# Will this change to a Trainium2 kernel pass its check?

The kernel runs 3 model parts in a row (olmo, olmoed, whisper) on the 8 cores of one Trainium2 chip. It is written with Tile and Bass and kept as a source tree under src/, which a build step joins into one file. The check builds it, runs it in the instruction-level simulator with the race detector on, and compares the outputs with a reference. The source before the change passes.

## The change

~~~diff
--- a/src/whisper/cross_kv.py
+++ b/src/whisper/cross_kv.py
@@ -22,43 +22,44 @@
             self.fill.emit(1)
         if self.tiles == t + 1:
             self.fill.flush()
-    def frames(self, half):
-        return slice(384 * half, 384 * half + 384)
+    def frames(self, part, parts):
+        n = KEYS // parts
+        return slice(n * part, n * (part + 1))
     def mem_tiles(self, t, half):
         k = self.k
-        at = f"k{(2 * t + half) % 3}" if t < 3 else f"S{t % 2}{'ab'[half]}"
+        at = f"k{(2 * t + half) % 3}" if t < 2 else f"S{t % 2}{'ab'[half]}"
         ps = k.bank(at, [128, 5, 128], BF, "memT_ps")
         transposes(k, ps, [k.mem_raw[t][:, 5 * half + i::KT] for i in range(5)])
         self.fill.flush()
         [copy] = copies(k, "DA"[half] if self.n_T >= PLAN["e0"] else "A")
         self.n_T += 1
         self.fill.later(copy, self.memT[:, 5 * half:5 * half + 5, 128 * t:128 * t + 128], ps[:])
-    def keys(self, half, i):
-        k, nc, frames = self.k, self.k.nc, self.frames(half)
+    def keys(self, third, i):
+        k, nc, frames = self.k, self.k.nc, self.frames(third, 3)
         if i == 0:
             self.fill.flush()
-            self.kp = [k.bank((("k0", "k1"), ("k2", "k1"))[half][p], name="k_ps") for p in range(2)]
+            self.kp = [k.bank((("k0", "k1"), ("k2", "k1"), ("k0", "k1"))[third][p], name="k_ps") for p in range(2)]
         for p, ps in enumerate(self.kp):
             weight = k.w_ck[:, i, 128 * p:128 * p + 128]
-            nc.tensor.matmul(ps[:, 0:384], weight, self.memT[:, i, frames], start=(i == 0), stop=(i == KT - 1))
+            nc.tensor.matmul(ps[:, 0:256], weight, self.memT[:, i, frames], start=(i == 0), stop=(i == KT - 1))
         if i == KT - 1:
-            if half == 0:
+            if third == 0:
                 vbias_columns(k, "t0")
             for p, ps in enumerate(self.kp):
-                self.fill.later(nc.scalar.activation, self.KTp[:, p, frames], ps[:, 0:384], AF.Identity, bias=k.vb[:, p:p + 1])
+                self.fill.later(nc.scalar.activation, self.KTp[:, p, frames], ps[:, 0:256], AF.Identity, bias=k.vb[:, p:p + 1])
     def last_head_keys(self, first, _):
         k, nc = self.k, self.k.nc
         if first == 0:
             self.k4 = k.bank("k0", name="k4_ps")
         for i in (first, first + 1):
             for half in range(2):
-                out, frames = self.k4[64 * half:64 * half + 64, 0:384], self.memT[:, i, self.frames(half)]
+                out, frames = self.k4[64 * half:64 * half + 64, 0:384], self.memT[:, i, self.frames(half, 2)]
                 nc.tensor.matmul(out, k.w_ck[:, i, 256:320], frames, start=(i == 0), stop=(i == KT - 1))
         if first == KT - 2:
             self.keys_done = True
             for half in range(2):
                 rows = slice(64 * half, 64 * half + 64)
-                dst = self.KTp[64:128, 2, self.frames(half)]
+                dst = self.KTp[64:128, 2, self.frames(half, 2)]
                 self.fill.later(nc.scalar.activation, dst, self.k4[rows, 0:384], AF.Identity, bias=k.vb[rows, 2:3])
     def values(self, t, part):
         k = self.k
--- a/src/whisper/loads.py
+++ b/src/whisper/loads.py
@@ -17,10 +17,11 @@
 def first_loads(k):
     k.maps("mem_raw")
     rows = row_parts(k, "b_k", "b_v", "b_q", "b_o", "b_cq", "b_co", "b_down")
-    return [audio(k, (0, 1), PLAN["piece"]), audio(k, (2, 3), PLAN["piece"]), Load(*gb_parts(k, "a"), *gb_parts(k, "cm"), *rows, *vbias_parts(k))]
+    first = [audio(k, (0, 1), PLAN["piece"]), weight(k, "w_ck", PLAN["piece"])]
+    return [*first, Load(*gb_parts(k, "a"), *gb_parts(k, "cm"), *rows, *vbias_parts(k))]
 def input_loads(k):
-    names = ("w_k", "w_v", "w_q", "w_ck")
-    return [*(weight(k, n) for n in names), audio(k, (4, 5)), Load(*out_parts(k, "w_o"))]
+    qkv = [weight(k, n) for n in ("w_k", "w_v", "w_q")]
+    return [*qkv, audio(k, (2, 3)), audio(k, (4, 5)), Load(*out_parts(k, "w_o"))]
 def query_loads(k):
     return [weight(k, "w_cq", PLAN["piece"])]
 def value_weight_loads(k):
--- a/src/whisper/plan.py
+++ b/src/whisper/plan.py
@@ -30,12 +30,12 @@
     reuse={"mixA": "mix", "down0": "mix", "x2": "x1", "rows": "x1", "down1": "mixB", "rows1": "outputs"},
 )
 PLAN = {
-    "ln_a": 8, "warm_a": 2, "qkvw": 4, "e3w": 14, "e4w": 17, "e5w": 2, "ln_m": 4,
-    "e0": 8, "e1": 10, "e2": 19, "ln_c": 1, "cq": 1, "per_pair": 2,
+    "ln_a": 5, "warm_a": 2, "qkvw": 4, "e3w": 14, "e4w": 17, "e5w": 2, "ln_m": 4,
+    "e0": 4, "keys": 10, "e1": 10, "e2": 23, "ln_c": 0, "cq": 1, "per_pair": 2,
     "rescale_at": 3,
     "piece": 1280,
-    "kv_order": "T00 T01 T10 T11 T20 T21 T30 T31 K00 T40 K01 T41 K02 K03 T50 K04 T51 K05 K06 K07 K08 K09 "
-                "K10 K11 K12 K13 K14 K15 K16 K17 K18 K19 H0 H2 H4 H6 H8 "
+    "kv_order": "T00 T01 T10 T11 K00 K01 K02 K03 K04 K05 K06 K07 K08 K09 T20 T21 T30 T31 T40 T41 T50 T51 "
+                "K10 K11 K12 K13 K14 K15 K16 K17 K18 K19 K20 K21 K22 K23 K24 K25 K26 K27 K28 K29 H0 H2 H4 H6 H8 "
                 "V00 V01 V10 V11 V20 V21 V30 V31 V40 V41 V50 V51",
     "v_evac": "AAADDD",
 }
--- a/src/whisper/stages.py
+++ b/src/whisper/stages.py
@@ -29,7 +29,8 @@
 def start(k):
     k.fill.emit(PLAN["e0"])
     k.fill.flush()
-    k.gb_a = gain_bias_evac(k, "a", gain_bias_rows(k, "a", "k0"), k.nc.scalar.copy)[0]
+    k.gb_a = gain_bias_evac(k, "a", gain_bias_rows(k, "a", "k2"), k.nc.scalar.copy)[0]
+    k.fill.emit(PLAN["keys"])
 def first_norm(k, arrived):
     keep_warm_behind(k, PLAN["ln_a"], "S1", arrived)
     hT = ln_input(k)
~~~

## Review

The diff changes src/whisper/cross_kv.py: keys now run in thirds, and mem_tiles changes its bank choice at t < 2. Which banks, tiles and fill operations does the file use, and how does it read the kv_order string?

~~~text
$ cat -n src/whisper/cross_kv.py | sed -n '1,80p'
1	from src.common.isa import AF, BF
2	from src.common.order import apart
3	from src.common.products import contract, copies, transposes
4	from src.whisper.config import GH, KEYS, KT
5	from src.whisper.plan import PLAN
6	from src.whisper.vectors import vbias_columns
7	class CrossKV:
8	    def __init__(self, k):
9	        self.k, self.fill, self.n, self.n_T, self.keys_done, self.tiles = k, k.fill, 0, 0, False, 0
10	        self.memT = k.tile("memT", [128, KT, KEYS], area="later", at=44)
11	        self.KTp = k.tile("KTp", [128, 3, KEYS], area="later", at=59)
12	        k.nc.gpsimd.memset(self.KTp[0:64, 2, :], 0.0)
13	        unit = {"T": self.mem_tiles, "K": self.keys, "H": self.last_head_keys, "V": self.values}
14	        for what in PLAN["kv_order"].split():
15	            self.fill.add(unit[what[0]], int(what[1]), int(what[2:] or 0))
16	    def need_keys(self):
17	        while not self.keys_done:
18	            self.fill.emit(1)
19	        self.fill.flush()
20	    def need_values(self, t):
21	        while self.tiles <= t:
22	            self.fill.emit(1)
23	        if self.tiles == t + 1:
24	            self.fill.flush()
25	    def frames(self, half):
26	        return slice(384 * half, 384 * half + 384)
27	    def mem_tiles(self, t, half):
28	        k = self.k
29	        at = f"k{(2 * t + half) % 3}" if t < 3 else f"S{t % 2}{'ab'[half]}"
30	        ps = k.bank(at, [128, 5, 128], BF, "memT_ps")
31	        transposes(k, ps, [k.mem_raw[t][:, 5 * half + i::KT] for i in range(5)])
32	        self.fill.flush()
33	        [copy] = copies(k, "DA"[half] if self.n_T >= PLAN["e0"] else "A")
34	        self.n_T += 1
35	        self.fill.later(copy, self.memT[:, 5 * half:5 * half + 5, 128 * t:128 * t + 128], ps[:])
36	    def keys(self, half, i):
37	        k, nc, frames = self.k, self.k.nc, self.frames(half)
38	        if i == 0:
39	            self.fill.flush()
40	            self.kp = [k.bank((("k0", "k1"), ("k2", "k1"))[half][p], name="k_ps") for p in range(2)]
41	        for p, ps in enumerate(self.kp):
42	            weight = k.w_ck[:, i, 128 * p:128 * p + 128]
43	            nc.tensor.matmul(ps[:, 0:384], weight, self.memT[:, i, frames], start=(i == 0), stop=(i == KT - 1))
44	        if i == KT - 1:
45	            if half == 0:
46	                vbias_columns(k, "t0")
47	            for p, ps in enumerate(self.kp):
48	                self.fill.later(nc.scalar.activation, self.KTp[:, p, frames], ps[:, 0:384], AF.Identity, bias=k.vb[:, p:p + 1])
49	    def last_head_keys(self, first, _):
50	        k, nc = self.k, self.k.nc
51	        if first == 0:
52	            self.k4 = k.bank("k0", name="k4_ps")
53	        for i in (first, first + 1):
54	            for half in range(2):
55	                out, frames = self.k4[64 * half:64 * half + 64, 0:384], self.memT[:, i, self.frames(half)]
56	                nc.tensor.matmul(out, k.w_ck[:, i, 256:320], frames, start=(i == 0), stop=(i == KT - 1))
57	        if first == KT - 2:
58	            self.keys_done = True
59	            for half in range(2):
60	                rows = slice(64 * half, 64 * half + 64)
61	                dst = self.KTp[64:128, 2, self.frames(half)]
62	                self.fill.later(nc.scalar.activation, dst, self.k4[rows, 0:384], AF.Identity, bias=k.vb[rows, 2:3])
63	    def values(self, t, part):
64	        k = self.k
65	        if part == 0:
66	            self.fill.flush()
67	            self.n += 1
68	            self.vp = k.bank(f"k{self.n % 2}", name="v_ps")
69	        ps, steps = self.vp, range(5 * part, 5 * part + 5)
70	        contract(k, ps[:, 0:320], lambda i: self.memT[:, i, 128 * t:128 * t + 128], lambda i: k.w_cv[:, i, :], steps, part == 0, part == 1)
71	        if part == 1:
72	            self.tiles += 1
73	            [copy] = copies(k, PLAN["v_evac"][t])
74	            self.fill.later(self.store_values, copy, t, ps)
75	    def store_values(self, copy, t, ps):
76	        evac = copy(self.k.Vaug[:, t, :, 0:64], ps[:, 0:320].rearrange("p (h d) -> p h d", h=GH))
77	        apart(self.k, evac, self.k.ones_fill[t], "values and ones are alternating columns, which Tile takes as one span")
~~~

Lines 27-48 showed banks k0, k1, k2 for tiles below the t limit, S names beyond it, and later() evacuations ended by flush(). The diff sends t=2 to S0a and S0b and emits PLAN keys in start(). What stands around start() in src/whisper/stages.py, and which banks and fill emits do the first stages use?

~~~text
$ cat -n src/whisper/stages.py | sed -n '1,75p'
1	from src.common.order import Fill
2	from src.common.place import Side
3	from src.common.products import keep_warm, keep_warm_behind
4	from src.whisper.config import HALF, T
5	from src.whisper.cross_attn import cross_attention, cross_maxima, cross_output, cross_queries
6	from src.whisper.cross_kv import CrossKV
7	from src.whisper.layernorm import ln_gathered, ln_input
8	from src.whisper.loads import down_loads, query_loads, value_loads, value_weight_loads
9	from src.whisper.masks import build_perm, copy_x_own, finish_masks
10	from src.whisper.mlp import mlp
11	from src.whisper.plan import PHASE, PLAN
12	from src.whisper.self_attn import project_qkv, self_attention, self_output
13	from src.whisper.vectors import gain_bias_evac, gain_bias_rows
14	def receive_buffers(k):
15	    shared = PHASE.tiles(k)
16	    for t, n in ((k.recs_f, 3), (k.recmA, 1), (k.recmB, 2)):
17	        k.nc.gpsimd.memset(t[:, 8 * n * HALF:], 0.0)
18	    k.recs = k.recs_f[:, 0:24 * HALF].rearrange("p (r c) -> p r c", r=8)
19	    k.recd = (k.recd0[:], k.recd1[:])
20	    return shared
21	def prepare(k):
22	    k.maps("gates")
23	    k.side = Side(k, "const")
24	    build_perm(k)
25	    finish_masks(k)
26	def prepare_keys(k):
27	    k.fill = Fill()
28	    k.kv = CrossKV(k)
29	def start(k):
30	    k.fill.emit(PLAN["e0"])
31	    k.fill.flush()
32	    k.gb_a = gain_bias_evac(k, "a", gain_bias_rows(k, "a", "k0"), k.nc.scalar.copy)[0]
33	def first_norm(k, arrived):
34	    keep_warm_behind(k, PLAN["ln_a"], "S1", arrived)
35	    hT = ln_input(k)
36	    copy_x_own(k)
37	    return hT
38	def self_attention_half(k, hT):
39	    keep_warm(k, PLAN["warm_a"], "S1")
40	    qkv = project_qkv(k, hT)
41	    keep_warm(k, PLAN["qkvw"], "S1", 256)
42	    self_attention(k, *qkv)
43	    k.stream(query_loads(k), behind=k.ex.let_go(k.mix[0:1, 0, 0:1]))
44	    k.nc.gpsimd.memset(k.recf[:, 1:], 0.0)
45	    k.fill.emit(PLAN["e1"])
46	    sent = self_output(k)
47	    k.stream(value_weight_loads(k), behind=sent)
48	    k.fill.emit(PLAN["e2"])
49	def cross_attention_half(k):
50	    hT = ln_gathered(k, k.rec1, k.gb_c, k.perm[:], "c")
51	    k.stream(value_loads(k), behind=k.gates["ln_c"])
52	    cross_queries(k, hT)
53	    diag = cross_maxima(k)
54	    k.stream(down_loads(k), behind=k.gates["maxima"])
55	    cross_attention(k, diag)
56	    cross_output(k)
57	def last_norm(k):
58	    k.hT_m = ln_gathered(k, k.rec2, k.gb_m, k.c.ident[0:T, 0:T], "m")
59	def last_product(k):
60	    mlp(k, k.hT_m)
~~~

Lines 29-48 showed start() using k0 for gain_bias_rows and flushing only before it; the diff moves that to k2 and then emits ten key steps with no flush after. Line 1 imports Fill from src/common/order.py. When do emit, later and flush issue an evacuation that stays pending after those key steps?

~~~text
$ cat -n src/common/order.py | sed -n '1,60p'
1	from concourse import mybir
2	class Pipeline:
3	    def __init__(self, k, name, *hops):
4	        self.sems = {h: k.tc.alloc_semaphore(f"{name}_{h}") for h in hops}
5	        self.count, self.done = dict.fromkeys(hops, 0), {}
6	        self.section = k.tc.tile_critical(name=name, done=self.done)
7	    def __enter__(self):
8	        self.section.__enter__()
9	        return self
10	    def __exit__(self, *error):
11	        for hop, n in self.count.items():
12	            self.done.setdefault((self.sems[hop], n), [])
13	        return self.section.__exit__(*error)
14	    def signal(self, hop, instruction, tiles=()):
15	        instruction.then_inc(self.sems[hop], 1)
16	        self.count[hop] += 1
17	        if tiles:
18	            self.done[self.sems[hop], self.count[hop]] = list(tiles)
19	    def wait(self, engine, hop, count=None):
20	        engine.wait_ge(self.sems[hop], self.count[hop] if count is None else count)
21	class Fill:
22	    def __init__(self):
23	        self.units, self.late = [], []
24	    def add(self, fn, *args):
25	        self.units.append((fn, args))
26	    def emit(self, n):
27	        for _ in range(min(n, len(self.units))):
28	            fn, args = self.units.pop(0)
29	            fn(*args)
30	    def drain(self):
31	        self.emit(len(self.units))
32	        self.flush()
33	    def later(self, fn, *args, **how):
34	        self.late.append((fn, args, how))
35	    def flush(self):
36	        while self.late:
37	            fn, args, how = self.late.pop(0)
38	            fn(*args, **how)
39	def follow(tc, later, earlier, why):
40	    sync = mybir.DependencyInfo(mybir.DependencyClass.Sync, mybir.DependencyReason.DATA)
41	    tc.add_manual_dep(later, earlier.ins.name, sync, reason=why)
42	def apart(k, a, b, why):
43	    k.tc.declare_no_dep(a.ins, b.ins, reason=why)
~~~

Lines 26-38 showed that emit alone never issues the deferred copies, flush does; so the k0 and k1 evacuations queued at K09 stay unissued until some flush. Hazard one: project_qkv or self_attention, called at lines 40-42 of stages.py, may take k0 or k1 first. Which banks and flushes does self_attn.py use before e1?

~~~text
$ cat -n src/whisper/self_attn.py | sed -n '1,80p'
1	from src.common.exchange import GATHER
2	from src.common.isa import ALU, F32, bcast_lead, bcast_mid
3	from src.common.products import contract
4	from src.common.softmax import exponents, inverse_ln, row_max
5	from src.whisper.config import COLS, GH, HALF, KT, PAIR_AT, T
6	from src.whisper.layernorm import residual_payload, split_residual
7	from src.whisper.vectors import gain_bias_evac, gain_bias_rows, open_with_bias
8	def project_qkv(k, hTs):
9	    nc, (flat, hT) = k.nc, hTs
10	    k_ps, v_ps = k.bank("S0a", name="k_s_ps"), k.bank("S0b", name="v_s_ps")
11	    pk = k_ps[:, 0:3 * T].rearrange("p (a t) -> p a t", a=3)
12	    q_ps = k.bank("t0", name="q_s_ps")
13	    pq = q_ps[:, 0:3 * HALF].rearrange("p (a t) -> p a t", a=3)
14	    def proj(ps, n, w, t):
15	        for p, at in enumerate(PAIR_AT):
16	            nc.tensor.matmul(ps[:, p, :], k.row[n][:, at:at + 128], k.c.ones[0:1, 0:t], start=True, stop=False)
17	            contract(k, ps[:, p, :], lambda i: w[:, i, at:at + 128], lambda i: hT[:, i, 0:t], range(KT), first=False)
18	    kT = k.tile("kT", [128, 3, T], area="act")
19	    v = k.tile("v", [T, GH + 1, 64], area="act")
20	    nc.gpsimd.memset(v[:, GH, :], 0.0)
21	    proj(pk, "b_k", k.w_k, T)
22	    nc.scalar.copy(kT[:], pk[:])
23	    open_with_bias(k, v_ps[:, 0:320], "b_v")
24	    contract(k, v_ps[:, 0:320], lambda i: flat[:, T * i:T * i + 128], lambda i: k.w_v[:, i, :], range(KT), first=False)
25	    nc.scalar.copy(v[:, 0:GH, :], v_ps[0:T, 0:320].rearrange("t (h d) -> t h d", h=GH))
26	    proj(pq, "b_q", k.w_q, HALF)
27	    nc.vector.tensor_scalar(k.QBs[64:128, :, 1, :], pq[64:128, :, :], 0.125, None, ALU.mult)
28	    nc.scalar.mul(k.QBs[0:64, 0:2, 0, :], pq[0:64, 0:2, :], 0.125)
29	    return kT, v
30	def diagonals(k, ident, x, name):
31	    n = x.shape[0]
32	    d = k.tile(name, [n, GH, n], area="act")
33	    k.nc.vector.tensor_tensor(d[:], bcast_lead(ident, GH), bcast_mid(x[:], n), ALU.mult)
34	    return d
35	def head_at(h):
36	    return (h // 2, h % 2) if h < 4 else (2, 1)
37	def self_attention(k, kT, v):
38	    nc, QB, ident, ones = k.nc, k.QBs, k.c.ident, k.c.ones
39	    s_ps, t_ps = k.bank("S1a", name="sa_ps"), k.bank("S1b", name="st_s_ps")
40	    s5 = s_ps[0:HALF, 0:GH * T].rearrange("q (h k) -> q h k", h=GH)
41	    nc.tensor.matmul(s5[:], ident[0:HALF, 0:HALF], bcast_lead(k.maskq[:], GH), start=True, stop=False)
42	    for h in range(GH):
43	        p, s = head_at(h)
44	        nc.tensor.matmul(s5[:, h, :], QB[:, p, s, :], kT[:, p, :], start=False, stop=(h == GH - 1))
45	    gb = gain_bias_rows(k, "cm", "k1")
46	    nm = k.tile("nm_s", [HALF, GH], F32, "const")
47	    row_max(k, nm[:], s5[:])
48	    diag = diagonals(k, ident[0:HALF, 0:HALF], nm, "diag_s")
49	    k.gb_c, k.gb_m = gain_bias_evac(k, "cm", gb)
50	    tq = GH * HALF
51	    t5 = t_ps[0:T, 0:tq]
52	    nc.tensor.matmul(t5.rearrange("k (h q) -> k h q", h=GH), ident[0:T, 0:T], bcast_lead(k.maskk[:], GH), start=True, stop=False)
53	    for p in range(3):
54	        q = QB[:, p, p // 2:, :].rearrange("d s t -> d (s t)")
55	        nc.tensor.matmul(t5[:, 2 * HALF * p:min(2 * HALF * (p + 1), tq)], kT[:, p, :], q, start=False, stop=False)
56	    nc.tensor.matmul(t5, ones[0:HALF, 0:T], diag[:].rearrange("q h t -> q (h t)"), start=False, stop=True)
57	    pT = k.tile("pT_s", [T, GH, HALF], area="act")
58	    exponents(k, pT[:], t5.rearrange("k (h q) -> k h q", h=GH))
59	    O, L = k.bank("S0a", [128, 3, HALF], name="o_s_ps"), k.bank("S0b", [128, 3, HALF], name="l_s_ps")
60	    def per_head(dst, src):
61	        for h in range(GH):
62	            lo, n = 64 * (h % 2), (1 if h < 4 else 2)
63	            nc.tensor.matmul(dst[lo:lo + 64 * n, h // 2, :], src(h, n), pT[:, h, :], start=True, stop=True)
64	    rl = k.tile("rl_s", [128, 3, HALF], F32, "act")
65	    per_head(L, lambda h, n: ones[0:T, 0:64 * n])
66	    inverse = inverse_ln(k, rl[:], L[:])
67	    next(inverse)
68	    per_head(O, lambda h, n: v[:, h:h + n, :].rearrange("t h d -> t (h d)"))
69	    next(inverse)
70	    k.gates["mix"] = nc.vector.tensor_tensor(k.mix[:].rearrange("p t b -> p b t"), O[:], rl[:], ALU.mult)
71	    k.ex.swap(k.recs, k.mix[:].rearrange("p t b -> p (t b)"), "mix", repeat=GATHER)
72	def self_output(k):
73	    nc = k.nc
74	    yps = k.bank("t0", name="y1_ps")
75	    y, at = yps[:, 0:COLS], [(g, b) for g in range(4) for b in range(3)]
76	    open_with_bias(k, y, "b_o")
77	    nc.tensor.matmul(y, k.c.ident[0:T, :], k.x_own[:], start=False, stop=False)
78	    mixT = lambda i: k.recs_f[:, 288 * at[i][0] + at[i][1]:288 * at[i][0] + at[i][1] + 3 * 127 + 1:3]
79	    contract(k, y, mixT, lambda i: k.w_o[:, *at[i], :], range(len(at)), first=False)
80	    pay = residual_payload(k, yps[0:T, 0:COLS], "1")
~~~

Line 45 of self_attn.py puts gain_bias_rows on k1, and no flush or emit appears in lines 8-71; the k1 evacuation queued at K09 looks still pending there. What places in src/ flush, emit or drain the fill, and where are k.bank, gain_bias_rows and vbias_columns defined?

~~~text
$ grep -rnE 'fill\.(flush|emit|drain|later)|need_keys|need_values|def bank|def gain_bias_rows|def vbias_columns|def ln_input|start\(k\)|first_norm|prepare_keys|def keep_warm' src
src/whisper/cross_attn.py:20:    k.fill.emit(PLAN["cq"])
src/whisper/cross_attn.py:26:    k.kv.need_keys()
src/whisper/cross_attn.py:38:        k.fill.emit(PLAN["per_pair"])
src/whisper/cross_attn.py:70:        k.kv.need_values(t)
src/whisper/cross_attn.py:76:        k.fill.emit(1)
src/whisper/cross_attn.py:87:    k.fill.drain()
src/whisper/stages.py:26:def prepare_keys(k):
src/whisper/stages.py:29:def start(k):
src/whisper/stages.py:30:    k.fill.emit(PLAN["e0"])
src/whisper/stages.py:31:    k.fill.flush()
src/whisper/stages.py:33:def first_norm(k, arrived):
src/whisper/stages.py:45:    k.fill.emit(PLAN["e1"])
src/whisper/stages.py:48:    k.fill.emit(PLAN["e2"])
src/whisper/cross_kv.py:16:    def need_keys(self):
src/whisper/cross_kv.py:18:            self.fill.emit(1)
src/whisper/cross_kv.py:19:        self.fill.flush()
src/whisper/cross_kv.py:20:    def need_values(self, t):
src/whisper/cross_kv.py:22:            self.fill.emit(1)
src/whisper/cross_kv.py:24:            self.fill.flush()
src/whisper/cross_kv.py:32:        self.fill.flush()
src/whisper/cross_kv.py:35:        self.fill.later(copy, self.memT[:, 5 * half:5 * half + 5, 128 * t:128 * t + 128], ps[:])
src/whisper/cross_kv.py:39:            self.fill.flush()
src/whisper/cross_kv.py:48:                self.fill.later(nc.scalar.activation, self.KTp[:, p, frames], ps[:, 0:384], AF.Identity, bias=k.vb[:, p:p + 1])
src/whisper/cross_kv.py:62:                self.fill.later(nc.scalar.activation, dst, self.k4[rows, 0:384], AF.Identity, bias=k.vb[rows, 2:3])
src/whisper/cross_kv.py:66:            self.fill.flush()
src/whisper/cross_kv.py:74:            self.fill.later(self.store_values, copy, t, ps)
src/whisper/vectors.py:26:def gain_bias_rows(k, t, at):
src/whisper/vectors.py:35:def vbias_columns(k, at):
src/whisper/layernorm.py:23:        k.fill.emit(PLAN["ln_c"])
src/whisper/layernorm.py:33:def ln_input(k):
src/schedule.py:64:        whisper_stages.prepare_keys(whisper)
src/schedule.py:73:        hT = whisper_stages.first_norm(whisper, olmoed.halves[0:TEXT, 0])
src/common/products.py:29:def keep_warm(k, n, bank, cols=512):
src/common/products.py:34:def keep_warm_behind(k, n, bank, arrived):
src/common/products.py:39:def keep_warm_in(k, n, ps):
src/common/arena.py:46:    def bank(self, i, shape, dtype=F32, name="ps"):
src/common/program.py:32:    def bank(self, at, shape=(128, 512), dtype=F32, name="ps"):
src/olmo/stages.py:17:def start(k):
src/olmo/stages.py:133:    k.fill.emit(3)
src/olmo/stages.py:140:    k.fill.drain()
(42 lines in all)
~~~

The grep printed eight lines that flush or drain, and neither the self_attn.py lines nor schedule.py holds a flush between start and e1; bank is defined at program.py line 32 and arena.py line 46. How does the arena place bank k1, taken anew at self_attn.py line 45, against the earlier k_ps tile?

~~~text
$ cat -n src/common/arena.py | sed -n '1,75p'
1	from itertools import combinations, cycle
2	from typing import NamedTuple
3	from concourse import mybir
4	from src.common.isa import BF, F32, PSUM
5	KIB = 1024
6	ZONES = {"low": (0, 64), "mid": (64, 32), "high": (96, 32), "turn": (128, 32), "const": (160, 8), "rest": (168, 39.75)}
7	BANK_BYTES = 2048
8	class Span(NamedTuple):
9	    zone: str
10	    lo: float = 0
11	    size: float | None = None
12	    over: tuple = ()
13	    def range(self):
14	        start, whole = ZONES[self.zone]
15	        first = int((start + self.lo) * KIB)
16	        return first, first + int((whole - self.lo if self.size is None else self.size) * KIB)
17	def check_areas(layer, spans):
18	    for m, n in combinations(spans, 2):
19	        (a, b), (c, d) = spans[m].range(), spans[n].range()
20	        assert b <= c or d <= a or m in spans[n].over or n in spans[m].over, f"{layer}: areas {m} and {n} share bytes"
21	class Area:
22	    def __init__(self, pool, name, span):
23	        self.pool, self.name, self.places = pool, name, {}
24	        self.lo, self.hi = span.range()
25	        self.next = self.lo
26	    def tile(self, name, shape, dtype=BF, at=None):
27	        size = mybir.dt.size(dtype)
28	        for n in shape[1:]:
29	            size *= n
30	        size = -(-size // 32) * 32
31	        if at is not None:
32	            offset = self.lo + int(at * KIB)
33	        else:
34	            offset, room = self.places.setdefault(name, (self.next, size))
35	            assert size <= room, f"{name}: the first tile of this name was smaller"
36	            self.next = max(self.next, offset + room)
37	        assert self.lo <= offset and offset + size <= self.hi, f"{name}: area {self.name} is {offset + size - self.hi} bytes too small"
38	        return self.pool.tile(shape, dtype, name=name, tag=f"{name}_{offset}", offset=offset)
39	class Arena:
40	    def __init__(self, tc, stack):
41	        self.sbuf = stack.enter_context(tc.tile_pool(name="arena", bufs=1))
42	        self.psum = stack.enter_context(tc.tile_pool(name="banks", bufs=1, space=PSUM))
43	    def areas(self, layer, spans):
44	        check_areas(layer, spans)
45	        return {name: Area(self.sbuf, f"{layer}.{name}", span) for name, span in spans.items()}
46	    def bank(self, i, shape, dtype=F32, name="ps"):
47	        return self.psum.tile(shape, dtype, name=f"{name}_b{i}", tag=f"{name}_b{i}", offset=BANK_BYTES * i)
48	class Banks:
49	    def __init__(self, arena, names, turn):
50	        self.arena, self.names, self.turn = arena, names, cycle(turn)
51	    def tile(self, at, shape, dtype=F32, name="ps"):
52	        return self.arena.bank(self.names.get(at, at), shape, dtype, name)
53	    def next(self, shape, dtype=F32):
54	        return self.arena.bank(next(self.turn), shape, dtype)
~~~

The same grep put the k-level bank at program.py line 32, called with names such as k1, S0a and t0. How does that method turn a name into a PSUM bank?

~~~text
$ cat -n src/common/program.py | sed -n '1,65p'
1	from src.common.arena import Arena, Banks, Span
2	from src.common.constants import Constants
3	from src.common.exchange import Exchange
4	from src.common.isa import BF, F32
5	from src.common.stream import Stream
6	class Program:
7	    def __init__(self, tc, ins, outs, stack):
8	        self.tc, self.nc, self.ins, self.outs = tc, tc.nc, ins, outs
9	        self.arena, self.stream, self.ex = Arena(tc, stack), Stream(tc), Exchange(tc)
10	        self.constants = Constants(tc.nc, self.arena.areas("all", {"const": Span("const", 0, 4.5)})["const"])
11	        self.pid = tc.nc.scalar.partition_id()
12	class Layer:
13	    def __init__(self, program, name, out, areas, banks=None, turn=()):
14	        self.tc, self.nc, self.c, self.pid = program.tc, program.nc, program.constants, program.pid
15	        self.stream, self.ex, self.out = program.stream, program.ex, program.outs[out]
16	        self.ins = {k[len(name) + 1 :]: v for k, v in program.ins.items() if k.startswith(name + "_")}
17	        self.areas = program.arena.areas(name, areas)
18	        self.banks = Banks(program.arena, banks or {}, turn)
19	        self.taken = {*dir(self), "taken"}
20	    def tile(self, name, shape, dtype=BF, area="small", at=None):
21	        assert name not in self.taken, f"{name} is not a name for a tile"
22	        t = self.areas[area].tile(name, shape, dtype, at)
23	        setattr(self, name, t)
24	        return t
25	    def tiles(self, name, n, shape, dtype=BF, area="small"):
26	        ts = [self.tile(f"{name}{i}", shape, dtype, area) for i in range(n)]
27	        setattr(self, name, ts)
28	        return ts
29	    def maps(self, *names):
30	        for name in names:
31	            setattr(self, name, {})
32	    def bank(self, at, shape=(128, 512), dtype=F32, name="ps"):
33	        return self.banks.tile(at, list(shape), dtype, name)
34	    def turn(self, shape, dtype=F32):
35	        return self.banks.next(shape, dtype)
~~~

Arena.bank at line 47 places each bank name's tile at a fixed PSUM offset with a tag from name and bank, and Layer.bank resolves names through Banks.names. So k_ps and the gain-bias tile share an address. How does the Tile pool handle a use of a tile after an overlapping one was allocated at the same offset?

~~~text
$ grep -rnE '(overlap|released|use.after|stale|deadlock|Deadlock).*(tile|offset|slot|pool|cycle|sched)|raise .*(release|overlap|offset)' lib/concourse
(library or docs, not printed)
~~~

program.py showed that Layer.bank takes its map from the layer's construction. gain_bias_rows (vectors.py line 26) takes the bank name and decides what tile goes on k1, and vbias_columns (line 35) what goes on t0. Which tiles, names and readers do they create?

~~~text
$ cat -n src/whisper/vectors.py | sed -n '1,60p'
1	from src.common.isa import BF, F32
2	from src.common.products import row_on_all, transposes
3	from src.common.stream import as_row
4	from src.whisper.config import COLS, D, KT
5	ROWS = {"b_k": 320, "b_q": 320, "b_v": 320, "b_o": COLS, "b_co": COLS, "b_down": COLS, "b_cq": 320}
6	def vector_tiles(k):
7	    k.gb_rows = {t: k.tile("gb_" + t, [2 * len(t), D], area="early") for t in ("a", "cm")}
8	    k.row = {n: k.tile("row_" + n, [1, w], area="early") for n, w in ROWS.items()}
9	    k.nc.vector.memset(k.tile("vbias", [20, 128], area="const")[:], 0.0)
10	def gb_parts(k, t):
11	    names = [p + c for c in t for p in ("g_", "b_")]
12	    return [(k.gb_rows[t], k.gb_rows[t][i:i + 1, :], as_row(k.ins[n])) for i, n in enumerate(names)]
13	def row_parts(k, *names):
14	    return [(k.row[n], as_row(k.ins[n])) for n in names]
15	def vbias_parts(k):
16	    t, ck = k.vbias, k.ins["b_ck"]
17	    parts = [(t, t[0:2, :], ck[0:256].rearrange("(k p) -> k p", p=128))]
18	    for half in range(2):
19	        parts.append((t, t[2:3, 64 * half:64 * half + 64], ck[256:320].rearrange("(o n) -> o n", o=1)))
20	    parts.append((t, t[3:8, :], k.ins["b_up"][:].rearrange("(k p) -> k p", p=128)))
21	    src = k.ins["b_cv"][:].rearrange("(g c) -> g c", g=4)
22	    for b in range(3):
23	        w = 128 if b < 2 else 64
24	        parts.append((t, t[8 + 4 * b:12 + 4 * b, 0:w], src[:, 128 * b:128 * b + w]))
25	    return parts
26	def gain_bias_rows(k, t, at):
27	    n = 2 * len(t)
28	    ps = k.bank(at, [128, KT, n], BF, "gbT_" + t)
29	    transposes(k, ps, [k.gb_rows[t][:, i::KT] for i in range(KT)], k.c.ident[0:n, 0:n])
30	    return ps
31	def gain_bias_evac(k, t, ps, copy=None):
32	    gb = k.tile("gbf_" + t, [128, 2 * len(t), KT], F32, "const")
33	    (copy or k.nc.vector.tensor_copy)(gb[:], ps[:].rearrange("p k i -> p i k"))
34	    return [(gb[:, 2 * i, :], gb[:, 2 * i + 1, :]) for i in range(len(t))]
35	def vbias_columns(k, at):
36	    ps = k.bank(at, [128, 20], BF, "vbT")
37	    k.nc.tensor.transpose(ps[:], k.vbias[:], k.c.ident[0:20, 0:20])
38	    k.nc.vector.tensor_copy(k.tile("vb", [128, 8], F32, "const")[:], ps[:, 0:8])
39	    k.nc.vector.tensor_copy(k.tile("bcv", [128, 12], area="const")[:], ps[:, 8:20])
40	def open_with_bias(k, ps, name):
41	    row_on_all(k, ps, k.row[name][:, 0:ps.free_size()], stop=False)
~~~

vectors.py line 28 gives the rows a gbT_ tile on the named bank, apart from k_ps's tag at line 47 of arena.py. The library grep pointed to tile_autobufs.py line 3614, about live tiles on one place, and to tile_scheduler.py lines 103-179, about deadlock dumps.

~~~text
$ cat -n lib/concourse/tile_autobufs.py | sed -n '3560,3630p'
(library or docs, not printed)
~~~

What do the docs say about a tile waiting for a release that lies later in program order, and does each engine keep that order?

~~~text
$ grep -rnE '[Dd]eadlock|offset=|program order|releas' docs
(library or docs, not printed)
~~~

Layer.bank takes names through a map the layer is built with, not yet seen. Which bank numbers does src/whisper give the names, so that a clash of k_ps with gbT_cm on k1 is settled, and S0a with S1?

~~~text
$ grep -rnE 'BANKS|banks|"?k[012]"?[:=]|"?S[01][ab]?"?[:=]|"t0"?[:=]' src/whisper
src/whisper/plan.py:16:BANK = {"k0": 0, "k1": 1, "k2": 2, "t0": 3, "S0": 4, "S0a": 4, "S0b": 5, "S1": 6, "S1a": 6, "S1b": 7}
~~~

The plan.py line 16 puts k0, k1, k2, t0, S0a, S0b, S1a, S1b on banks 0 to 7, so k1 is one bank for k_ps and gbT_cm. The docs page 02-tile.md says at line 48, of tiles placed with offset=, that the first write of a tile is held back until earlier-written tiles on the same bytes are used for the last time. Its line 206, on manual_schedule regions, says that the compile deadlocks if the slot an instruction needs is freed only by a later one on that same engine. Does the check stop with that wait cycle?

## Verdict

1. The change emits ten key steps in start(), after gain_bias_rows moved from k0 to k2. K09 queues two activations with fill.later (cross_kv.py 47-48) that read k_ps on k0 and k1.
2. Before, stages.py 30-31 emitted only transposes and flushed them; keys began in e1 (stages.py 45), after self_attention.
3. Now nothing flushes after K09: emit (order.py 26-29) does not, and self_attn.py 8-71 has no flush or emit. The next one is in T20 (cross_kv.py 32), from e1.
4. In between, self_attn.py 45 calls gain_bias_rows on k1, another tag at the same offset (arena.py 47, vectors.py 28, plan.py 16: k1 is bank 1).
5. This weighs most. The gbT_cm transposes must wait for the k_ps reader, the activation written later. That activation stands on the scalar engine behind the exponents of line 58, likely scalar too; these need the t5 matmuls of lines 52-56, written after the gbT_cm transposes. The wait then closes a cycle between two engines, likely a deadlock at build; line 206 of the docs page names only the case of one engine.
6. T20 and T21 on S0a and S0b come after self_attention in source order, and t0 for vbias_columns precedes q_ps: no pending copy was seen there.
7. Open: the load order of w_ck and audio, and keep_warm's tiles on S1; loads.py was not read. Also open is whether the scheduler could hoist the activation.

Forecast: deadlock.

## The check

~~~text
tile_stack_olmo_olmoed_whisper.py: 49 modules, 2312 lines
E   concourse.bass_interp.DeadlockException: Deadlock detected!
E   Tile gbT_cm_b1_3403 (needed by I-3404, InstMatmult from src/common/products.py:17) is waiting for a slot of tag 'gbT_cm_b1' (without tag= or offset=, a tile's tag is its name) of pool 'banks' (bufs=1); live tiles on the bytes of that tag's free slots: k_ps_b1_3072.
E   If tiles on the same bytes must be live at the same time, give one of them other bytes, for example with offset= or a larger ring window.
Core 0 deadlocked waiting for tile slot gbT_cm_b1_3403 (space=PSUM, bytes=262144, tag=Some("gbT_cm_b1_banks_98")) in I-3404
(cores stuck: [0]; every core's waits and its program are in check.log)
1 failed
~~~

## Finding the cause

The build stopped as forecast: gbT_cm_b1 waits for k_ps on bank 1. With the keys done early, k2 may be the bank to give the rows at self_attn.py line 45. Which src/whisper lines take banks, and which of them lie between start and the flush of T20, or between e2 and the next flush?

~~~text
$ grep -rnE 'bank\(|gain_bias_rows\(|keep_warm|vbias_columns\(|"[kSt][012][ab]?"' src/whisper
src/whisper/cross_attn.py:3:from src.common.products import contract, keep_warm
src/whisper/cross_attn.py:12:    qps = k.bank("S0a", name="q_ps")
src/whisper/cross_attn.py:30:        S = {s: k.bank(f"S{s}", [128, 2, 512], name="sc_ps") for s in heads}
src/whisper/cross_attn.py:52:    ps = k.bank("t0", name="a_ps")
src/whisper/cross_attn.py:60:    ol = k.bank("k2", name="ol_ps")
src/whisper/cross_attn.py:63:        st = k.bank(("S0a", "S0b", "S1a", "S1b")[t % 4], name="st_ps")
src/whisper/cross_attn.py:108:    keep_warm(k, PLAN["e3w"], "S1")
src/whisper/cross_attn.py:109:    yps = k.bank("t0", name="y2_ps")
src/whisper/cross_attn.py:122:    keep_warm(k, PLAN["e4w"], "k0")
src/whisper/stages.py:3:from src.common.products import keep_warm, keep_warm_behind
src/whisper/stages.py:32:    k.gb_a = gain_bias_evac(k, "a", gain_bias_rows(k, "a", "k2"), k.nc.scalar.copy)[0]
src/whisper/stages.py:35:    keep_warm_behind(k, PLAN["ln_a"], "S1", arrived)
src/whisper/stages.py:40:    keep_warm(k, PLAN["warm_a"], "S1")
src/whisper/stages.py:42:    keep_warm(k, PLAN["qkvw"], "S1", 256)
src/whisper/cross_kv.py:31:        ps = k.bank(at, [128, 5, 128], BF, "memT_ps")
src/whisper/cross_kv.py:41:            self.kp = [k.bank((("k0", "k1"), ("k2", "k1"), ("k0", "k1"))[third][p], name="k_ps") for p in range(2)]
src/whisper/cross_kv.py:47:                vbias_columns(k, "t0")
src/whisper/cross_kv.py:53:            self.k4 = k.bank("k0", name="k4_ps")
src/whisper/cross_kv.py:69:            self.vp = k.bank(f"k{self.n % 2}", name="v_ps")
src/whisper/mlp.py:2:from src.common.products import contract, copies, keep_warm
src/whisper/mlp.py:10:    keep_warm(k, PLAN["e5w"], "k0")
src/whisper/mlp.py:11:    ps = k.bank("t0", name="sum_ps")
src/whisper/mlp.py:19:    U = [k.bank(at, name="up_ps") for at in ("k0", "k1", "k2", "t0")]
src/whisper/mlp.py:33:    for h, at in enumerate((("S0a", "S0b"), ("S1a", "S1b"))):
src/whisper/mlp.py:35:        sums = [k.bank(b, [128, 4, COLS // 2], name="dn_ps") for b in at]
src/whisper/plan.py:16:BANK = {"k0": 0, "k1": 1, "k2": 2, "t0": 3, "S0": 4, "S0a": 4, "S0b": 5, "S1": 6, "S1a": 6, "S1b": 7}
src/whisper/vectors.py:26:def gain_bias_rows(k, t, at):
src/whisper/vectors.py:28:    ps = k.bank(at, [128, KT, n], BF, "gbT_" + t)
src/whisper/vectors.py:35:def vbias_columns(k, at):
src/whisper/vectors.py:36:    ps = k.bank(at, [128, 20], BF, "vbT")
src/whisper/self_attn.py:10:    k_ps, v_ps = k.bank("S0a", name="k_s_ps"), k.bank("S0b", name="v_s_ps")
src/whisper/self_attn.py:12:    q_ps = k.bank("t0", name="q_s_ps")
src/whisper/self_attn.py:39:    s_ps, t_ps = k.bank("S1a", name="sa_ps"), k.bank("S1b", name="st_s_ps")
src/whisper/self_attn.py:45:    gb = gain_bias_rows(k, "cm", "k1")
src/whisper/self_attn.py:59:    O, L = k.bank("S0a", [128, 3, HALF], name="o_s_ps"), k.bank("S0b", [128, 3, HALF], name="l_s_ps")
src/whisper/self_attn.py:74:    yps = k.bank("t0", name="y1_ps")
src/whisper/layernorm.py:3:from src.common.products import keep_warm, transposes
src/whisper/layernorm.py:18:    for (_, ks), at in zip(EVAC, ("S0a", "S1a", "S0b", "S1b")):
src/whisper/layernorm.py:19:        ps = k.bank(at, [128, len(ks), T], BF, f"tr_{tag}{at}")
src/whisper/layernorm.py:25:        keep_warm(k, PLAN["ln_m"], "t0")
~~~

The fill.emit list showed layernorm.py line 23 emitting PLAN ln_c, which the change sets from 1 to 0, so the H evacuation on k0 may wait longer. Which banks does layernorm.py take around that emit?

~~~text
$ cat -n src/whisper/layernorm.py | sed -n '1,70p'
1	from src.common.isa import AF, ALU, BF, F32
2	from src.common.norms import inv_rms
3	from src.common.products import keep_warm, transposes
4	from src.whisper.config import COLS, D, EPS, KT, PAD, T
5	from src.whisper.plan import PLAN
6	EVAC = (("D", (0, 1, 2)), ("A", (3, 4)), ("D", (5, 6, 7)), ("A", (8, 9)))
7	READY = (0, 3, 1, 4, 2, 5, 8, 6, 9, 7)
8	def rstd_of(k, mv, tag):
9	    rstd = k.tile("rstd_" + tag, [T, 1], F32, "const")
10	    inv_rms(k, rstd[:], mv[:, 1:2], EPS)
11	    return rstd
12	def transpose_h(k, h, gb, perm, tag):
13	    nc, (gain, bias) = k.nc, gb
14	    flat = k.tile("hT_" + tag, [128, KT * T + PAD], area="act_m" if tag == "m" else "act")
15	    nc.gpsimd.memset(flat[:, KT * T:], 0.0)
16	    hT = flat[:, 0:KT * T].rearrange("p (k t) -> p k t", k=KT)
17	    views = []
18	    for (_, ks), at in zip(EVAC, ("S0a", "S1a", "S0b", "S1b")):
19	        ps = k.bank(at, [128, len(ks), T], BF, f"tr_{tag}{at}")
20	        views.append(ps)
21	        transposes(k, ps, [h[:, i::KT] for i in ks], perm)
22	    if tag == "c":
23	        k.fill.emit(PLAN["ln_c"])
24	    if tag == "m":
25	        keep_warm(k, PLAN["ln_m"], "t0")
26	    for (eng, ks), ps in zip(EVAC, views):
27	        for n, i in enumerate(ks):
28	            if eng == "D":
29	                nc.vector.tensor_scalar(hT[:, i, :], ps[:, n, :], gain[:, i:i + 1], bias[:, i:i + 1], ALU.mult, ALU.add)
30	            else:
31	                nc.scalar.activation(hT[:, i, :], ps[:, n, :], AF.Identity, bias=bias[:, i:i + 1], scale=gain[:, i:i + 1])
32	    return flat, hT
33	def ln_input(k):
34	    v, x = k.nc.vector, k.x[0:T, 0:D]
35	    st, mv = k.tile("st_a", [T, 4, 6], F32, "const"), k.tile("mv_a", [T, 2], F32, "const")
36	    for i in range(4):
37	        v.bn_stats(st[:, i, :], x[:, 320 * i:320 * (i + 1)])
38	    v.bn_aggr(mv[:], st[:])
39	    rstd = rstd_of(k, mv, "a")
40	    h = k.tile("h_a", [T, D], area="act")
41	    v.tensor_scalar(h[:], x, mv[:, 0:1], rstd[:], ALU.subtract, ALU.mult)
42	    return transpose_h(k, h, k.gb_a, k.perm[:], "a")
43	def residual_payload(k, ps, tag):
44	    pay = k.tile("pay_" + tag, [T, 86], F32, "act_m")
45	    pb = pay[:].bitcast(BF)[:, 0:COLS]
46	    k.nc.vector.tensor_copy(pb, ps)
47	    k.nc.vector.bn_stats(pay[:, 80:86], pb)
48	    return pay
49	def split_residual(k, x, tag):
50	    xb, rest = k.tile("xb_" + tag, [T, COLS], area="act_m"), k.tile("xr_" + tag, [T, COLS], F32, "act_m")
51	    k.nc.gpsimd.tensor_copy(xb[:], x[:])
52	    k.nc.gpsimd.tensor_tensor(rest[:], x[:], xb[:], ALU.subtract)
53	    return xb, rest
54	def ln_gathered(k, rec, gb, perm, tag):
55	    v = k.nc.vector
56	    mv = k.tile("mv_" + tag, [T, 2], F32, "const")
57	    k.gates["ln_" + tag] = v.bn_aggr(mv[:], rec[:, :, 80:86])
58	    rstd = rstd_of(k, mv, tag)
59	    x = rec[:].bitcast(BF)[:, :, 0:COLS]
60	    h = k.tile("h_" + tag, [T, D], area="act_m" if tag == "m" else "act")
61	    v.tensor_scalar(h[:].rearrange("t (r c) -> t r c", r=8), x, mv[:, 0:1], rstd[:], ALU.subtract, ALU.mult)
62	    return transpose_h(k, h, gb, perm, tag)
~~~

The fill.emit list showed cross_attn.py lines 20 and 38 emitting fill units and line 26 requiring the keys. With ln_c at 0, those lines hold the first flush after e2. Which banks does cross_attn.py take ahead of that flush?

~~~text
$ cat -n src/whisper/cross_attn.py | sed -n '1,70p'
1	from src.common.exchange import GATHER
2	from src.common.isa import ALU, AX, F32
3	from src.common.products import contract, keep_warm
4	from src.common.softmax import exponents, inverse_ln, row_max
5	from src.whisper.config import COLS, GH, HALF, KT, NKT, PAIR_AT, T
6	from src.whisper.layernorm import READY, residual_payload
7	from src.whisper.plan import PLAN
8	from src.whisper.self_attn import diagonals
9	from src.whisper.vectors import open_with_bias
10	def cross_queries(k, hTs):
11	    nc, QB, hT = k.nc, k.QB, hTs[1]
12	    qps = k.bank("S0a", name="q_ps")
13	    for p, at in enumerate(PAIR_AT):
14	        bias = k.row["b_cq"][:, at:at + 128]
15	        nc.tensor.matmul(qps[:, T * p:T * p + T], bias, k.c.ones[0:1, 0:T], start=(p == 0), stop=False, skip_group_check=True)
16	    for n, i in enumerate(READY):
17	        for p, at in enumerate(PAIR_AT):
18	            weight, out = k.w_cq[:, i, at:at + 128], qps[:, T * p:T * p + T]
19	            nc.tensor.matmul(out, weight, hT[:, i, :], start=False, stop=(n == KT - 1), skip_group_check=True)
20	    k.fill.emit(PLAN["cq"])
21	    q3 = qps[:, 0:3 * T].rearrange("p (a t) -> p a t", a=3)
22	    nc.scalar.mul(QB[64:128, :, 1, :], q3[64:128, :, :], 0.125)
23	    nc.vector.tensor_scalar(QB[0:64, 0:2, 0, :], q3[0:64, 0:2, :], 0.125, None, ALU.mult)
24	def cross_maxima(k):
25	    nc, KTp = k.nc, k.kv.KTp
26	    k.kv.need_keys()
27	    mloc = k.tile("mloc", [T, GH], F32, "act")
28	    for p in range(3):
29	        heads = (0, 1) if p < 2 else (1,)
30	        S = {s: k.bank(f"S{s}", [128, 2, 512], name="sc_ps") for s in heads}
31	        for n in range(2):
32	            for s in heads:
33	                at, rows = T * (2 * p + s), slice(64 * s, 64 * s + 64)
34	                nc.tensor.matmul(S[s][:, n, 0:384], k.QBf[rows, at:at + 128], KTp[rows, p, 384 * n:384 * n + 384], start=True, stop=True)
35	        for s in heads:
36	            h = min(2 * p + s, GH - 1)
37	            row_max(k, mloc[:, h:h + 1], S[s][0:T, :, 0:384], AX.XY, negate=False)
38	        k.fill.emit(PLAN["per_pair"])
39	    swapped = [(k.mrec[0:HALF, :], mloc[HALF:T, :]), (k.mrec[HALF:T, :], mloc[0:HALF, :])]
40	    k.ex.to_pair(swapped, "maxima", [k.mrec[:]])
41	    k.tile("mb", [T, GH], area="const")
42	    k.gates["maxima"] = nc.vector.tensor_copy(k.mb[:], mloc[:])
43	    return diagonals(k, k.nident[:], k.mb, "diag_c")
44	def rescale(k):
45	    v = k.nc.vector
46	    theirs, top, a = k.tile("mb_r", [T, GH], area="const"), k.tile("top", [T, GH], F32, "const"), k.tile("a", [T, GH], F32, "const")
47	    v.tensor_copy(theirs[:], k.mrec[:])
48	    v.tensor_tensor(top[:], k.mb[:], theirs[:], ALU.max)
49	    v.tensor_tensor(top[:], k.mb[:], top[:], ALU.subtract)
50	    exponents(k, a[:], top[:])
51	    d = diagonals(k, k.c.ident[0:T, 0:T], a, "diag_a")
52	    ps = k.bank("t0", name="a_ps")
53	    k.nc.tensor.matmul(ps[:, 0:480], k.c.ones[0:T, :], d[:].rearrange("q h t -> q (h t)"), start=True, stop=True)
54	    A = k.tile("A", [128, GH, T], F32, "act_c")
55	    k.nc.scalar.copy(A[:], ps[:, 0:480].rearrange("p (h t) -> p h t", h=GH))
56	    return A
57	def weigh_frames(k, diag):
58	    nc, QB, KTp = k.nc, k.QB, k.kv.KTp
59	    pT = k.tile("pT_c", [128, NKT, GH * T], area="act_c")
60	    ol = k.bank("k2", name="ol_ps")
61	    dg = diag[:].rearrange("q h t -> q (h t)")
62	    def scores(t):
63	        st = k.bank(("S0a", "S0b", "S1a", "S1b")[t % 4], name="st_ps")
64	        nc.tensor.matmul(st[:, 0:480], k.c.ones[0:T, :], dg, start=True, stop=False)
65	        for p in range(3):
66	            cols, q = slice(2 * T * p, min(2 * T * (p + 1), 5 * T)), QB[:, p, p // 2:, :].rearrange("d s t -> d (s t)")
67	            nc.tensor.matmul(st[:, cols], KTp[:, p, 128 * t:128 * t + 128], q, start=False, stop=(p == 2))
68	        exponents(k, pT[:, t, :], st[:, 0:480])
69	    def weighted(t):
70	        k.kv.need_values(t)
~~~

The diff moves w_ck into first_loads and audio tiles two and three into input_loads of loads.py, left open in the verdict. Which tiles do those loads fill?

~~~text
$ cat -n src/whisper/loads.py | sed -n '1,60p'
1	from src.common.stream import Load, by_partition, weight_load
2	from src.whisper.config import COLS, D, HID, KT
3	from src.whisper.plan import EARLY, PLAN
4	from src.whisper.vectors import gb_parts, row_parts, vbias_parts
5	def weight(k, name, piece=None):
6	    return weight_load(k, name, "early" if name in EARLY else "later", piece)
7	def audio(k, tiles, piece=None):
8	    for t in tiles:
9	        k.mem_raw[t] = k.tile(f"mem_raw{t}", [128, D], area="early")
10	    return Load(*((k.mem_raw[t], k.ins["mem"][128 * t:128 * t + 128, :]) for t in tiles), piece=piece)
11	def out_parts(k, name):
12	    src = k.ins[name][:, :].rearrange("(g c) n -> c g n", g=4)
13	    t = k.tile(name, [128, 4, 3, COLS], area="early" if name in EARLY else "later")
14	    k.nc.gpsimd.memset(t[64:128, :, 2, :], 0.0)
15	    cuts = ((t[:, :, 0, :], 0, 128), (t[:, :, 1, :], 128, 256), (t[0:64, :, 2, :], 256, 320))
16	    return [(t, out, src[lo:hi, :, :]) for out, lo, hi in cuts]
17	def first_loads(k):
18	    k.maps("mem_raw")
19	    rows = row_parts(k, "b_k", "b_v", "b_q", "b_o", "b_cq", "b_co", "b_down")
20	    first = [audio(k, (0, 1), PLAN["piece"]), weight(k, "w_ck", PLAN["piece"])]
21	    return [*first, Load(*gb_parts(k, "a"), *gb_parts(k, "cm"), *rows, *vbias_parts(k))]
22	def input_loads(k):
23	    qkv = [weight(k, n) for n in ("w_k", "w_v", "w_q")]
24	    return [*qkv, audio(k, (2, 3)), audio(k, (4, 5)), Load(*out_parts(k, "w_o"))]
25	def query_loads(k):
26	    return [weight(k, "w_cq", PLAN["piece"])]
27	def value_weight_loads(k):
28	    return [weight(k, "w_cv")]
29	def value_loads(k):
30	    t, src = k.tile("w_up", [128, KT, HID], area="later"), by_partition(k.ins["w_up"])
31	    up = [(t, t[:, i:i + 2, :], src[:, i:i + 2, :]) for i in range(0, KT, 2)]
32	    return [Load(*up, *out_parts(k, "w_co"))]
33	def down_loads(k):
34	    k.w_down = [k.tile(f"w_down{j}", [128, D], area="later") for j in range(5)]
35	    return [Load(*((t, k.ins["w_down"][128 * j:128 * j + 128, :]) for j, t in enumerate(k.w_down)))]
~~~

The fill.emit list put prepare_keys at schedule.py line 64 and first_norm at line 73. In what order does schedule.py place the first loads, start, first_norm and self_attention_half, and does anything between them use the Whisper banks?

~~~text
$ cat -n src/schedule.py | sed -n '40,95p'
40	        olmoed_stages.prepare(olmoed)
41	        olmoed_stages.attention(olmoed)
42	        olmoed_stages.partial_rows(olmoed)
43	        olmoed_stages.routing(olmoed)
44	        olmoed.stream(olmoed_loads.late_expert_loads(olmoed))
45	        olmoed_stages.finished_rows(olmoed)
46	        olmo_stages.last_rows(olmo)
47	        olmoed.stream(olmoed_loads.down_loads(olmoed, range(5)))
48	        masks_on_pool(whisper)
49	        sums = olmoed_plan.SUMS.tiles(olmoed)
50	        olmoed.nc.gpsimd.memset(olmoed.halves[TEXT:, 1:], 0.0)
51	        olmoed_stages.experts(olmoed)
52	        whisper_stages.prepare(whisper)
53	    return sums
54	def run_olmoed(olmo, olmoed, whisper, sums):
55	    overflow(olmoed)
56	    keep_warm(olmoed, 6, "warm")
57	    with olmoed.ex.phase(olmoed_plan.SUMS, sums):
58	        vector_tiles(whisper)
59	        whisper.stream(whisper_loads.first_loads(whisper))
60	        down(olmoed)
61	        sums_to_all(olmoed, olmoed.y, olmoed.halves, TEXT)
62	        fills_on_pool(whisper)
63	        inputs = whisper_loads.input_loads(whisper)
64	        whisper_stages.prepare_keys(whisper)
65	        sent = olmoed.ex.let_go(olmoed.y[0:1, 0:1])
66	        whisper.stream(inputs, behind=sent)
67	        whisper_stages.start(whisper)
68	        whisper.tile("x", [P, D], area="x")
69	        add_halves(olmoed, olmoed.halves, whisper.x, range(3), slice(0, TEXT))
70	        sums_to_rank0(olmoed, olmoed.y, olmoed.halves, TEXT)
71	def run_whisper(olmo, olmoed, whisper):
72	    with whisper.ex.phase(whisper_plan.PHASE, [*whisper_stages.receive_buffers(whisper), olmo.mix_all0]):
73	        hT = whisper_stages.first_norm(whisper, olmoed.halves[0:TEXT, 0])
74	        add_halves(olmoed, olmoed.halves, whisper.x, (3,), slice(0, TEXT))
75	        add_halves(olmoed, olmoed.halves, whisper.x, range(4), slice(TEXT, P))
76	        whisper_stages.self_attention_half(whisper, hT)
77	        whisper_stages.cross_attention_half(whisper)
78	        whisper.ex.to_rank0(olmo.out_all, "rows1")
79	        whisper_stages.last_norm(whisper)
80	        stores = [
81	            store(olmo, olmo.out[0:P, :], olmoed.x[:], whisper.nc.sync),
82	            store_slots(olmo, olmo.out[P:, :], olmo.out_all, whisper.nc.sync),
83	            store(olmoed, olmoed.out[:, :], whisper.x[:], whisper.nc.sync),
84	        ]
85	        follow(whisper.tc, stores[0].ins, whisper.gates["ln_m"], "stores behind an exchange")
86	        whisper_stages.last_product(whisper)
87	    store(whisper, whisper.out[:, :], whisper.recf[:].rearrange("t r c -> t (r c)"), whisper.nc.sync)
~~~

A gbT_cm on k2 looks free, since k2 is used by gbT_a before start's keys and next at K10, cross_attn.py line 60 being much later; layernorm.py takes only S and t0 names. With T20 to T51 now behind self-attention, which areas of plan.py lie over one another, early and act included?

~~~text
$ cat -n src/whisper/plan.py | sed -n '1,45p'
1	from src.common.arena import Span
2	from src.common.exchange import Phase
3	from src.common.isa import F32
4	from src.whisper.config import COLS, GH, HALF, PAD, T
5	AREAS = {
6	    "early": Span("mid", 0, 64),
7	    "later": Span("low"),
8	    "act": Span("turn", 12),
9	    "act_m": Span("turn", 0, 8),
10	    "x": Span("turn", 8, 4),
11	    "const": Span("rest", 4, 4),
12	    "act_c": Span("rest", 8, 14),
13	    "recv": Span("rest", 23.75),
14	}
15	EARLY = ("w_k", "w_v", "w_q", "w_ck", "w_cq", "w_o")
16	BANK = {"k0": 0, "k1": 1, "k2": 2, "t0": 3, "S0": 4, "S0a": 4, "S0b": 5, "S1": 6, "S1a": 6, "S1b": 7}
17	PHASE = Phase(
18	    "recv",
19	    {
20	        **{name: ([128, n * (8 * HALF + PAD)],) for name, n in (("recs_f", 3), ("recmA", 1), ("recmB", 2))},
21	        "rec1": ([T, 8, 86], F32),
22	        "mrec": ([T, GH], F32),
23	        "orec": ([128, GH, HALF],),
24	        "rec2": ([T, 8, 86], F32),
25	        "recd0": ([T, 8, COLS // 2],),
26	        "recd1": ([T, 8, COLS // 2],),
27	        "recf": ([T, 8, COLS],),
28	    },
29	    sets=("mix", "x1", "maxima", "outputs", "mixB"),
30	    reuse={"mixA": "mix", "down0": "mix", "x2": "x1", "rows": "x1", "down1": "mixB", "rows1": "outputs"},
31	)
32	PLAN = {
33	    "ln_a": 5, "warm_a": 2, "qkvw": 4, "e3w": 14, "e4w": 17, "e5w": 2, "ln_m": 4,
34	    "e0": 4, "keys": 10, "e1": 10, "e2": 23, "ln_c": 0, "cq": 1, "per_pair": 2,
35	    "rescale_at": 3,
36	    "piece": 1280,
37	    "kv_order": "T00 T01 T10 T11 K00 K01 K02 K03 K04 K05 K06 K07 K08 K09 T20 T21 T30 T31 T40 T41 T50 T51 "
38	                "K10 K11 K12 K13 K14 K15 K16 K17 K18 K19 K20 K21 K22 K23 K24 K25 K26 K27 K28 K29 H0 H2 H4 H6 H8 "
39	                "V00 V01 V10 V11 V20 V21 V30 V31 V40 V41 V50 V51",
40	    "v_evac": "AAADDD",
41	}
~~~

The listing of self_attn.py holds no further bank names ahead of e1, and keep_warm takes S1 and k0 as an argument. Which bank does keep_warm_behind or keep_warm tie up, and does products.py make a tile there?

~~~text
$ grep -rnE 'def |bank\(|scalar\.|vector\.' src/common/products.py
2:def contract(k, out, lhsT, rhs, steps, first=True, last=True, **how):
6:def copies(k, letters):
7:    engine = {"A": k.nc.scalar.copy, "D": k.nc.vector.tensor_copy}
9:def column_blocks(k, out, width, letters, bank, product):
11:        ps, cols = bank(n), slice(width * n, width * (n + 1))
15:def transposes(k, ps, blocks, ident=None):
18:def transposed(k, out, ps, blocks, copy, ident=None):
21:def identity_products(k, ps, blocks, first=True, last=True):
24:def row_on_all(k, ps, row, start=True, stop=True):
26:def spread_rows(k, ps, rows):
29:def keep_warm(k, n, bank, cols=512):
31:        ps = k.bank(bank, [P, 512], F32, "warm")
34:def keep_warm_behind(k, n, bank, arrived):
35:    ps, rows = k.bank(bank, [P, 512], F32, "warm"), arrived.shape[0]
39:def keep_warm_in(k, n, ps):
~~~

Early begins at zone mid and k2 is free, and cross_kv.py lines 41 and 53 of the changed source show a second clash: the last third's k_ps on k0 stays pending when H0 takes k0. Which OLMoED areas lie in the mid zone that w_ck, now in the first loads, could overlay while other cores write there?

~~~text
$ grep -rnE 'Span|SUMS|halves|Phase|sums|BANK' src/olmoed/plan.py
1:from src.common.arena import Span
2:from src.common.exchange import Phase
7:    "low": Span("low"),
8:    "mid": Span("mid"),
9:    "attn": Span("high"),
10:    "high": Span("high", over=("attn",)),
11:    "const": Span("const", 5.75, 2.25),
12:    "early": Span("mid", 0, 16, over=("mid",)),
13:    "xT": Span("turn", 0, 4),
14:    "junk": Span("turn", 12, 4),
15:    "rows": Span("turn", 20, 4),
16:    "hidden": Span("turn", 0, 8, over=("xT",)),
17:    "over_a": Span("mid", 0, 20, over=("mid", "early")),
18:    "over_c": Span("mid", 20, 8, over=("mid",)),
19:    "tail": Span("turn", 8, 4),
20:    "turn": Span("turn", 12, over=("junk", "rows")),
21:    "x": Span("rest", 0, 4),
22:    "slots": Span("rest", 22.5, 3.5),
23:    "out": Span("rest", 26, 4),
24:    "over_b": Span("rest", 26, 12.75, over=("out",)),
25:    "late": Span("rest", 26, 12.75, over=("out", "over_b")),
26:    "cols": Span("rest", 38.75, 1),
36:BANK = {"warm": 5, "sums0": 6, "sums1": 7}
41:OVERFLOW = Phase("over_c", {"over_every": ([128, CORES, F],)}, sets=("over",))
42:SUMS = Phase("hidden", {"halves": ([T, CORES, DT],)}, sets=("y", "y_rest"))
~~~

The grep of products.py showed keep_warm and keep_warm_behind taking the bank given, S1 here, with the body from line 29 on. Does that warm tile have a reader that could remain pending on S1a when T30 takes it?

~~~text
$ cat -n src/common/products.py | sed -n '1,45p'
1	from src.common.isa import F32, P
2	def contract(k, out, lhsT, rhs, steps, first=True, last=True, **how):
3	    steps = list(steps)
4	    for n, i in enumerate(steps):
5	        k.nc.tensor.matmul(out, lhsT(i), rhs(i), start=first and n == 0, stop=last and n == len(steps) - 1, **how)
6	def copies(k, letters):
7	    engine = {"A": k.nc.scalar.copy, "D": k.nc.vector.tensor_copy}
8	    return [engine[c] for c in letters]
9	def column_blocks(k, out, width, letters, bank, product):
10	    for n, copy in enumerate(copies(k, letters)):
11	        ps, cols = bank(n), slice(width * n, width * (n + 1))
12	        product(ps[:], cols)
13	        last = copy(out[:, cols], ps[:])
14	    return last
15	def transposes(k, ps, blocks, ident=None):
16	    for j, block in enumerate(blocks):
17	        k.nc.tensor.transpose(ps[:, j], block, k.c.ident[:] if ident is None else ident)
18	def transposed(k, out, ps, blocks, copy, ident=None):
19	    transposes(k, ps, blocks, ident)
20	    copy(out, ps[:])
21	def identity_products(k, ps, blocks, first=True, last=True):
22	    for j, block in enumerate(blocks):
23	        k.nc.tensor.matmul(ps[:, j], block, k.c.ident[:], start=first and j == 0, stop=last, skip_group_check=True)
24	def row_on_all(k, ps, row, start=True, stop=True):
25	    k.nc.tensor.matmul(ps, k.c.ones[0:1, :], row, start=start, stop=stop)
26	def spread_rows(k, ps, rows):
27	    for j in range(8):
28	        k.nc.tensor.matmul(ps, k.c.spread[:, j], rows[:, j], start=j == 0, stop=j == 7, skip_group_check=True)
29	def keep_warm(k, n, bank, cols=512):
30	    if n:
31	        ps = k.bank(bank, [P, 512], F32, "warm")
32	        for _ in range(n):
33	            k.nc.tensor.matmul(ps[:, 0:cols], k.c.zeros[:, 0:P], k.c.zeros[:, 0:cols], start=True, stop=True)
34	def keep_warm_behind(k, n, bank, arrived):
35	    ps, rows = k.bank(bank, [P, 512], F32, "warm"), arrived.shape[0]
36	    k.nc.tensor.matmul(ps[:, 0:1], k.c.zeros[0:rows, 0:P], arrived[:, 0:1], start=True, stop=True)
37	    for _ in range(n):
38	        k.nc.tensor.matmul(ps[:], k.c.zeros[:, 0:P], k.c.zeros[:], start=True, stop=True)
39	def keep_warm_in(k, n, ps):
40	    rhs = k.c.zeros[:].rearrange("p (a b) -> p a b", a=4)
41	    for _ in range(n):
42	        k.nc.tensor.matmul(ps, k.c.zeros[:, 0:P], rhs, start=False, stop=False, skip_group_check=True)
~~~

The olmoed/plan.py lines put areas over each other in mid, with OVERFLOW at over_c. products.py lines 29-38 show the warm tile filled by matmuls and no reader there. Bank clashes remain at gbT_cm on k1 and, in the same way, at H0 on k0. Does giving both the bank k2 let the build order the kernel and the check pass?

The message names gbT_cm_b1, needed by a transpose, waiting for bytes that k_ps_b1 still holds. The change's kv_order and its emit of PLAN keys in start() run K00 to K09 before self-attention. K09 queues the readers of k0 and k1 with later(); the next flush is in T20, from e1. self_attn.py line 45 takes k1 before that, so its first write waits for an activation written later, likely behind the exponents on the same engine. The same fault lies in H0: the added third pair ("k0", "k1") leaves k_ps on k0 unread when last_head_keys takes k0, and no flush stands between K29 and H0. Bank k2 is free at both places: gbT_a is evacuated in start(), gbT_cm at line 49, and the K19 readers are flushed at K20.

~~~diff
--- a/src/whisper/cross_kv.py
+++ b/src/whisper/cross_kv.py
@@ -50,7 +50,7 @@
     def last_head_keys(self, first, _):
         k, nc = self.k, self.k.nc
         if first == 0:
-            self.k4 = k.bank("k0", name="k4_ps")
+            self.k4 = k.bank("k2", name="k4_ps")
         for i in (first, first + 1):
             for half in range(2):
                 out, frames = self.k4[64 * half:64 * half + 64, 0:384], self.memT[:, i, self.frames(half, 2)]
--- a/src/whisper/self_attn.py
+++ b/src/whisper/self_attn.py
@@ -42,7 +42,7 @@
     for h in range(GH):
         p, s = head_at(h)
         nc.tensor.matmul(s5[:, h, :], QB[:, p, s, :], kT[:, p, :], start=False, stop=(h == GH - 1))
-    gb = gain_bias_rows(k, "cm", "k1")
+    gb = gain_bias_rows(k, "cm", "k2")
     nm = k.tile("nm_s", [HALF, GH], F32, "const")
     row_max(k, nm[:], s5[:])
     diag = diagonals(k, ident[0:HALF, 0:HALF], nm, "diag_s")
~~~

The build likely orders the kernel, since gbT_cm and k4_ps then take a bank whose earlier readers are already issued, and the check likely passes with the early key steps and the thirds kept. A race from the moved w_ck load is the least settled risk.

~~~text
tile_stack_olmo_olmoed_whisper.py: 49 modules, 2312 lines
Relative error of output 0 in the simulator: 4.606e-03
Relative error of output 1 in the simulator: 5.827e-03
Relative error of output 2 in the simulator: 6.940e-03
1 passed
~~~

The fix was run again with one part left out at a time (lines of the changed kernel):
- src/whisper/cross_kv.py:53: needed; without it: E   concourse.bass_interp.DeadlockException: Deadlock detected!
- src/whisper/self_attn.py:45: needed; without it: E   concourse.bass_interp.DeadlockException: Deadlock detected!

## Why

In start() the change emits K00 to K09, and K09 queues through fill.later the activations that read k_ps on k0 and k1. The next flush is in T20, from e1, but self_attn.py line 45 takes k1 for gbT_cm first. The build stopped there: gbT_cm_b1 waited for a slot while k_ps_b1 was live on its bytes. Likewise K29 queued a reader of k0, and H0 took k0 for k4_ps with no flush between. Moving both to k2 passed; leaving out either edit deadlocked again, in lines naming no tile; which engines closed the wait was not isolated. In the source before the change and in the passing version, the bank's earlier readers were issued before gbT_cm and k4_ps took it; in the failing versions, at least one of the two took a bank with a reader still queued.

Read before the verdict: src/whisper/cross_kv.py:1-80, src/whisper/stages.py:1-75, src/common/order.py:1-60, src/whisper/self_attn.py:1-80, src/common/arena.py:1-75, src/common/program.py:1-65, src/whisper/vectors.py:1-60, lib/concourse/tile_autobufs.py:3560-3630.
